# Will this change to a Trainium2 kernel pass its check?

The kernel runs 3 model parts in a row (w2v, aftf, olmo1) on the 8 cores of one Trainium2 chip. It is written with Tile and Bass and kept as a source tree under src/, which a build step joins into one file. The check builds it, runs it in the instruction-level simulator with the race detector on, and compares the outputs with a reference. The source before the change passes.

## The change

~~~diff
--- a/src/common/arena.py
+++ b/src/common/arena.py
@@ -47,6 +47,11 @@
     def turns(self, n, shape, dtype, name):
         places = [self._take(shape, dtype) for _ in range(n)]
         return Turns(lambda i: self.arena.sbuf.tile(shape, dtype, name=name, offset=places[i % n]))
+    def sub(self, size):
+        at = self.at
+        self.at += -(-size // ALIGN) * ALIGN
+        assert self.at <= self.end
+        return Space(self.arena, self.zone, at, self.at)
     def over(self):
         return Space(self.arena, self.zone, self.at, self.end)
 
--- a/src/common/mlp.py
+++ b/src/common/mlp.py
@@ -1,4 +1,5 @@
-from src.common.base import ACT, KT, P
+from src.common.base import ACT, BF16, F32, KT, P
+from src.common.section import Counter, free, section, wait
 from src.common.stream import row_tiles
 HID = 4096
 BLOCK = 512
@@ -12,37 +13,56 @@
     return loads
 class Pass:
     LEAD = 2
-    def __init__(self, env, blocks, h, b_up, acc, ups, hids, js=range(HID // BLOCK), cols=slice(None), release=True):
-        self.env, self.blocks, self.h, self.b_up, self.acc, self.cols = env, blocks, h, b_up, acc, cols
-        self.ups, self.hids, self.release, self.at, self.open = ups, hids, release, 0, {}
-        self.tiles = [j * TILES + i for j in js for i in range(TILES)]
+    def __init__(self, env, blocks, h, b_up, acc, banks, space, js=range(HID // BLOCK), cols=slice(None), release=True):
+        n = cols.stop - cols.start
+        self.env, self.blocks, self.h, self.b_up, self.acc, self.cols, self.release = env, blocks, h, b_up, acc, cols, release
+        self.tiles, self.at = [j * TILES + i for j in js for i in range(TILES)], 0
+        name = f"mlp{cols.start}_{self.tiles[0]}"
+        self.ups = [env.arena.bank(b, [P, n], F32, f"{name}_up{b}") for b in banks]
+        self.hids = [space.tile([P, n], BF16, f"{name}_hid{i}") for i in range(self.LEAD + 2)]
+        self.pe, self.act = Counter(env, f"{name}_pe"), Counter(env, f"{name}_act")
     def left(self):
         return len(self.tiles) + self.LEAD - self.at
-    def step(self, count=1):
-        for _ in range(min(count, self.left())):
-            if self.at < len(self.tiles):
-                self._up(self.tiles[self.at])
-            if self.at >= self.LEAD:
-                self._down(self.tiles[self.at - self.LEAD])
-            self.at += 1
     def run(self):
         self.step(self.left())
-        return self
-    def _up(self, t):
-        nc, (j, i), ps = self.env.nc, divmod(t, TILES), self.ups()
-        w = self.blocks[2 * j].view
+    def step(self, count):
+        steps, over = range(self.at, self.at + min(count, self.left())), []
+        self.at += len(steps)
+        self.gelu_at, self.touched = {}, []
+        with section(self.env, "mlp", self.pe, self.act) as done:
+            for n in steps:
+                if n < len(self.tiles):
+                    self._up(n)
+                if n >= self.LEAD:
+                    over += self._down(done, n - self.LEAD)
+            free(done, self.pe, [t for t in self.touched if not any(t is b.slot for b in over)])
+            if self.act.value:
+                free(done, self.act, [self.b_up[0]])
+        for block in over:
+            block.done()
+    def _up(self, n):
+        nc, t, ps, hid = self.env.nc, self.tiles[n], self.ups[n % len(self.ups)], self.hids[n % len(self.hids)]
+        (j, i), act = divmod(t, TILES), self.h[:, :, self.cols]
+        self.touched += [self.blocks[2 * j].slot, self.h, ps, hid]
+        wait(nc.tensor, self.act, self.gelu_at.get(n - len(self.ups)))
         for k in range(KT):
-            nc.tensor.matmul(ps[:], w[:, k, i * P : (i + 1) * P], self.h[:, k, :], start=k == 0, stop=k == KT - 1)
-        hid = self.open[t] = self.hids()
-        nc.scalar.activation(hid[:], ps[:], ACT.Gelu_apprx_tanh, bias=self.b_up[:, t : t + 1])
-    def _down(self, t):
-        nc, (j, i), hid = self.env.nc, divmod(t, TILES), self.open.pop(t)
-        w = self.blocks[2 * j + 1].view
+            w = self.blocks[2 * j].view[:, k, i * P : (i + 1) * P]
+            last = nc.tensor.matmul(ps[:], w, act[:, k, :], start=k == 0, stop=k == KT - 1)
+        wait(nc.scalar, self.pe, self.pe.up(last))
+        self.gelu_at[n] = self.act.up(nc.scalar.activation(hid[:], ps[:], ACT.Gelu_apprx_tanh, bias=self.b_up[1][:, t : t + 1]))
+    def _down(self, done, n):
+        nc, t, hid = self.env.nc, self.tiles[n], self.hids[n % len(self.hids)]
+        j, i = divmod(t, TILES)
+        self.touched += [self.blocks[2 * j + 1].slot, hid, *self.acc.held]
+        wait(nc.tensor, self.act, self.gelu_at.get(n))
         for m in range(KT):
             start = t == 0 and self.acc.opens_bank(m)
-            out = self.acc[m][:, self.cols]
-            nc.tensor.matmul(out, w[:, i, m * P : (m + 1) * P], hid[:], start=start, stop=t == HID_TILES - 1, skip_group_check=True)
-        if self.release and i == TILES - 1:
-            self.blocks[2 * j].done()
-            self.blocks[2 * j + 1].done()
+            w = self.blocks[2 * j + 1].view[:, i, m * P : (m + 1) * P]
+            last = nc.tensor.matmul(self.acc[m][:, self.cols], w, hid[:], start=start, stop=t == HID_TILES - 1, skip_group_check=True)
+        self.pe.up(last)
+        if not (self.release and i == TILES - 1):
+            return []
+        pair = self.blocks[2 * j : 2 * j + 2]
+        free(done, self.pe, [b.slot for b in pair if any(t is b.slot for t in self.touched)])
+        return pair
 
--- /dev/null
+++ b/src/common/section.py
@@ -0,0 +1,24 @@
+from contextlib import contextmanager
+class Counter:
+    def __init__(self, env, name):
+        self.sem, self.value = env.tc.alloc_semaphore(name), 0
+    def up(self, instruction):
+        instruction.then_inc(self.sem, 1)
+        self.value += 1
+        return self.value
+@contextmanager
+def section(env, name, *counters):
+    done = {}
+    for counter in counters:
+        counter.value = 0
+    with env.tc.tile_critical(name=name, done=done):
+        yield done
+def free(done, counter, tiles, value=None):
+    value = counter.value if value is None else value
+    if value:
+        held = done.setdefault((counter.sem, value), [])
+        held += [t for t in tiles if not any(t is h for h in held)]
+def wait(engine, counter, value):
+    if value is not None:
+        engine.wait_ge(counter.sem, value)
+
--- a/src/common/stream.py
+++ b/src/common/stream.py
@@ -4,7 +4,7 @@
 SLOT = 4096
 class Block:
     def __init__(self, stream, srcs):
-        self.stream, self.srcs, self.views, self.over = stream, srcs, None, False
+        self.stream, self.srcs, self.views, self.slot, self.over = stream, srcs, None, None, False
         assert all(s.shape[0] == P for s in srcs) and sum(s.shape[1] * s.shape[2] for s in srcs) <= SLOT
     @property
     def view(self):
@@ -30,6 +30,7 @@
         while self.loaded < min(upto, len(self.blocks)):
             block = self.blocks[self.loaded]
             slot, at, block.views = self.slots(), 0, []
+            block.slot = slot
             for src in block.srcs:
                 _, k, n = src.shape
                 block.views.append(slot[:, at : at + k * n].rearrange("p (k n) -> p k n", k=k))
--- a/src/schedule.py
+++ b/src/schedule.py
@@ -69,24 +69,23 @@
     z = tail.tile([P, KT, OWN], F32, "w2v_z")
     h2 = tail.tile([P, KT, OWN], BF16, "w2v_h2")
     y = env.hold.tile([P, KT, OWN], BF16, "y0")
-    every = slice(0, OWN)
-    hids = {c.stop: tail.turns(4, [P, c.stop - c.start], BF16, f"w2v_hid{c.start}_{c.stop}") for c in (NEXT, REST)}
+    next_hids, rest_hids = tail.sub(1024), tail.sub(1024)
     scratch = tail.over()
     zb = scratch.tile([P, KT, OWN], BF16, "w2v_zb")
     res = own.residual(env, scratch, *held["rows"])
     warm(env, 4, 3.0)
     own.out_project(env, w2v.w_o, lands.mix, res, z, zb)
-    wide_hids = scratch.turns(4, [P, OWN], BF16, "w2v_hid")
+    full_hids = scratch.sub(1536)
     own.norm(env, scratch, z, zb, h2)
     acc = Accumulators(env, (5, 6, 7), OWN, "w2v_acc")
-    def mlp(js, cols, hid, banks, release):
-        ups = arena.banks(banks, [P, cols.stop - cols.start], F32, "w2v_up_ps")
-        return Pass(env, w2v.mlp, h2[:, :, cols], env.cols["w2v_b_up"], acc, ups, hid, js, cols, release)
-    mlp(range(0, FULL), every, wide_hids, (0, 1, 2), True).run()
+    def mlp(js, cols, banks, space, release):
+        b_up = (env.cols.tiles["w2v"], env.cols["w2v_b_up"])
+        return Pass(env, w2v.mlp, h2, b_up, acc, banks, space, js, cols, release)
+    mlp(range(0, FULL), slice(0, OWN), (0, 1, 2), full_hids, True).run()
     own.add_bias(env, z)
-    mlp(range(FULL, 8), NEXT, hids[NEXT.stop], (0, 1, 2), False).run()
+    mlp(range(FULL, 8), NEXT, (0, 1, 2), next_hids, False).run()
     env.stream.pause()
-    rest = mlp(range(FULL, 8), REST, hids[REST.stop], (0, 1), True)
+    rest = mlp(range(FULL, 8), REST, (0, 1), rest_hids, True)
     output.add_up(env, acc, z, y, NEXT)
     x, a = y[:, :, NEXT], tail.over()
     load = tables.switch(env, tables.LOGEXP)
~~~

## Review

Nothing has been printed yet besides the change itself, which moves the MLP pass into a manually synchronised critical section with counters. What does src/schedule.py place in the tail region, and what runs before, during and after the MLP passes?

~~~text
$ cat -n src/schedule.py | sed -n '1,80p'
1	from contextlib import ExitStack
2	from src.aftf import config as aftf_config
3	from src.aftf import loads as aftf_loads
4	from src.aftf import own as aftf_own
5	from src.aftf.features import Features
6	from src.aftf.mlp import SharedMlp
7	from src.aftf.near import Near
8	from src.common import tables
9	from src.common.arena import SLOTS, Arena
10	from src.common.base import BF16, ENG, F32, KT, P
11	from src.common.columns import Columns
12	from src.common.consts import Consts
13	from src.common.env import Env
14	from src.common.exchange import session
15	from src.common.lands import FirstLands, LastLands, SecondLands
16	from src.common.mlp import Pass
17	from src.common.order import wait_for
18	from src.common.project import Accumulators
19	from src.common.rows import to_rows
20	from src.common.stream import SLOT, Stream
21	from src.common.warm import warm
22	from src.olmo1 import config as olmo1_config
23	from src.olmo1 import entry, finish, glu
24	from src.olmo1 import loads as olmo1_loads
25	from src.olmo1.fold import Fold
26	from src.w2v import config as w2v_config
27	from src.w2v import loads as w2v_loads
28	from src.w2v import output, own
29	from src.w2v.attend import attend
30	from src.w2v.config import FULL, NEXT, OWN, REST
31	def run(tc, ins, outs):
32	    with ExitStack() as st:
33	        env = Env(tc, tc.nc, ins, outs)
34	        env.arena = Arena(st, tc)
35	        env.hold = env.arena.space("hold")
36	        st.enter_context(tc.manual_schedule(engines={ENG.PE, ENG.SP, ENG.Activation, ENG.DVE}))
37	        env.consts, env.cols = Consts(env), Columns()
38	        env.stream = Stream(env, env.arena.space("ring").turns(SLOTS, [P, SLOT], BF16, "slot"))
39	        plan = env.stream.plan
40	        weights = (
41	            w2v_loads.Weights(plan(w2v_loads.loads(ins))),
42	            aftf_loads.Weights(plan(aftf_loads.loads(ins))),
43	            olmo1_loads.Weights(plan(olmo1_loads.loads(ins))),
44	        )
45	        lands = FirstLands(env)
46	        with session(env, lands, 3):
47	            state = first_part(env, weights, lands)
48	        lands = SecondLands(env)
49	        with session(env, lands, 5):
50	            state = second_part(env, weights, lands, state)
51	        lands = LastLands(env)
52	        with session(env, lands, 4):
53	            last_part(env, weights[2], lands, state)
54	def first_part(env, weights, lands):
55	    arena, (w2v, aftf, _) = env.arena, weights
56	    side = arena.space("lands", skip=12 * 1024)
57	    held = {}
58	    def more_loads():
59	        env.cols.load(env, env.hold, 6, "w2v", w2v_config.VECTORS, env.nc.gpsimd)
60	        env.cols.load(env, env.hold, 7, "rest", aftf_config.VECTORS + olmo1_config.VECTORS, env.nc.gpsimd)
61	        held["near"] = Near(env, side)
62	        held["rows"] = own.load_rows(env, side)
63	    attend(env, more_loads, w2v, lands.mix)
64	    env.cols.turn(env, "w2v")
65	    env.cols.turn(env, "rest")
66	    near = held["near"]
67	    near.exponentials()
68	    tail = arena.space("work")
69	    z = tail.tile([P, KT, OWN], F32, "w2v_z")
70	    h2 = tail.tile([P, KT, OWN], BF16, "w2v_h2")
71	    y = env.hold.tile([P, KT, OWN], BF16, "y0")
72	    every = slice(0, OWN)
73	    hids = {c.stop: tail.turns(4, [P, c.stop - c.start], BF16, f"w2v_hid{c.start}_{c.stop}") for c in (NEXT, REST)}
74	    scratch = tail.over()
75	    zb = scratch.tile([P, KT, OWN], BF16, "w2v_zb")
76	    res = own.residual(env, scratch, *held["rows"])
77	    warm(env, 4, 3.0)
78	    own.out_project(env, w2v.w_o, lands.mix, res, z, zb)
79	    wide_hids = scratch.turns(4, [P, OWN], BF16, "w2v_hid")
80	    own.norm(env, scratch, z, zb, h2)
~~~

The tail holds w2v_z, w2v_h2 and the hids before scratch. What do lines 80 to 150 of src/schedule.py do with the rest pass, its step calls and the blocks that it releases?

~~~text
$ cat -n src/schedule.py | sed -n '80,150p'
80	    own.norm(env, scratch, z, zb, h2)
81	    acc = Accumulators(env, (5, 6, 7), OWN, "w2v_acc")
82	    def mlp(js, cols, hid, banks, release):
83	        ups = arena.banks(banks, [P, cols.stop - cols.start], F32, "w2v_up_ps")
84	        return Pass(env, w2v.mlp, h2[:, :, cols], env.cols["w2v_b_up"], acc, ups, hid, js, cols, release)
85	    mlp(range(0, FULL), every, wide_hids, (0, 1, 2), True).run()
86	    own.add_bias(env, z)
87	    mlp(range(FULL, 8), NEXT, hids[NEXT.stop], (0, 1, 2), False).run()
88	    env.stream.pause()
89	    rest = mlp(range(FULL, 8), REST, hids[REST.stop], (0, 1), True)
90	    output.add_up(env, acc, z, y, NEXT)
91	    x, a = y[:, :, NEXT], tail.over()
92	    load = tables.switch(env, tables.LOGEXP)
93	    norm = aftf_own.first_norm(env, a, x)
94	    h = a.tile([P, KT, 64], BF16, "aftf_h")
95	    mix = a.tile([P, aftf_config.TOKENS], BF16, "aftf_mix")
96	    norm.mean()
97	    norm.variance(load, then=tables.GELU)
98	    aftf_own.gather_norm(env, norm, h, lands.h1)
99	    rest.step(4)
100	    near.turn()
101	    f = Features(env, a.over(), aftf, lands.h1, near.turned)
102	    f.biases()
103	    rest.step(6)
104	    f.keys()
105	    env.stream.more(3, f.last)
106	    f.values()
107	    f.turn_keys()
108	    f.denominator()
109	    f.gates()
110	    f.turn_values()
111	    f.mix(mix[:])
112	    env.links.scatter([(lands.mix1[:], mix[:])], "R p (S a) -> S p R a")
113	    rest.step(6)
114	    o = aftf_own.Own(env, a.over(), x, aftf.w_o, lands.mix1)
115	    o.project()
116	    def finish_rest():
117	        rest.run()
118	        output.add_up(env, acc, z, y, REST)
119	    return o, y, rest, finish_rest
120	def second_part(env, weights, lands, state):
121	    (_, aftf, olmo1), (o, y, rest, finish_rest) = weights, state
122	    fold = Fold(env, o.space, olmo1.glu)
123	    o.second_norm()
124	    flat = "p k t -> p (k t)"
125	    env.links.gather([(lands.h2[:].rearrange("p r k t -> p r (k t)"), o.h[:].rearrange(flat))], "R p f -> S p R f")
126	    finish_rest()
127	    m = SharedMlp(env, o.space.over(), aftf, lands.h2, env.cols["aftf_b_mup"])
128	    m.biases()
129	    warm(env, 4, 2.5)
130	    fold.step(16)
131	    env.stream.more(5, m.up(0))
132	    for i in range(1, aftf_config.HID_TILES):
133	        fold.step(4)
134	        m.up(i)
135	    for i in range(KT):
136	        m.down(i)
137	        fold.step(1)
138	    m.send(lands.share)
139	    warm(env, 2, 4.5)
140	    fold.step(16)
141	    y1 = env.hold.tile([P, KT, 64], BF16, "y1")
142	    m.add_up(lands.share, o.z, y1)
143	    space = env.arena.space("work")
144	    entry.norm_gather(env, space, y1, lands.unit)
145	    y1_rows = to_rows(env, space, 4, y1[:], 64, "y1")
146	    y0_rows = output.turn_rows(env, space, y)
147	    warm(env, 5, 2.0)
148	    fold.step(12)
149	    hid, first = glu.hidden(env, space, olmo1.glu, lands.unit)
150	    env.stream.resume(first)
~~~

Lines 99 to 118 of src/schedule.py step the rest pass by 4, 6, 6 and then the remainder. Line 30 takes FULL, NEXT, OWN and REST from src/w2v/config.py. What are they, so that the sizes 1024 and 1536 can be checked?

~~~text
$ cat -n src/w2v/config.py | sed -n '1,19p'
1	from src.common.base import P
2	TOKENS = 1280
3	TILES = TOKENS // P
4	SEG = 640
5	SEGS = TOKENS // SEG
6	SEG_TILES = SEG // P
7	E = 64
8	HEADS = 2
9	SCALE = 0.125
10	EPS = 1e-5
11	CHUNKS = ((0, 2), (2, 5))
12	HALF = SEG // 2
13	TAIL, EVEN, ODD = 32, 64, 64
14	OWN = TAIL + EVEN + ODD
15	REST = slice(0, TAIL + EVEN)
16	NEXT = slice(TAIL + EVEN, OWN)
17	HEAD_ROWS = 1024
18	FULL = 3
19	VECTORS = ["w2v_b_o", "w2v_g_m", "w2v_b_m", "w2v_b_up", "w2v_b_down"]
~~~

OWN is 32 + 64 + 64 = 160, NEXT spans 64 and REST 96 columns, so four hids take 1280, 512 and 768 bytes, inside 1536, 1024 and 1024. Which pages in docs describe the critical section, its done map and the resetting of its counters?

~~~text
$ grep -rnE 'tile_critical|done=|critical section' docs
(library or docs, not printed)
~~~

The grep named docs/trainium-docs/programming-models/02-tile.md, lines 118 to 160, as the page on critical sections with and without done. What is promised there about tiles under one key, about accesses that the keys do not cover and about counting from the entry?

~~~text
$ cat -n docs/trainium-docs/programming-models/02-tile.md | sed -n '114,168p'
(library or docs, not printed)
~~~

Lines 147 and 168 of 02-tile.md say that counting starts at the section's entry, and that a tile has to be finished by the value it is listed under. Hazards so far: gelu reads and writes that outlast the pe count of rest.step(4) and step(6); held banks 0 and 1; column tile lookup. The pe count of a partial rest step covers the last two gelus by nothing yet read. What does src/aftf/near.py put on PE and ACT between rest.step(4) and rest.step(6)?

~~~text
$ cat -n src/aftf/near.py | sed -n '1,25p'
1	from src.common.base import ACT, ALU, AX, BF16, F32, P
2	from src.common.stream import fetch
3	from src.aftf.config import TILES, TOKENS
4	class Near:
5	    def __init__(self, env, space):
6	        self.env = env
7	        self.pos = space.tile([P, TILES, TOKENS], BF16, "pos")
8	        self.rows = space.tile([P, TILES, TOKENS], BF16, "near_rows")
9	        self.top = space.tile([P, TILES], F32, "pos_top")
10	        self.turned = env.hold.tile([P, TILES, TOKENS], BF16, "near_t")
11	        src = env.ins["aftf_pos"][:, :].rearrange("(t p) r -> p t r", p=P)
12	        fetch(env, env.tc.alloc_semaphore("pos"), self.pos, [(self.pos[:], src)], env.nc.gpsimd)
13	    def exponentials(self):
14	        nc, near = self.env.nc, self.rows
15	        nc.vector.tensor_reduce(self.top[:], self.pos[:], axis=AX.X, op=ALU.max, negate=True)
16	        for t in range(TILES):
17	            nc.scalar.activation(near[:, t, :], self.pos[:, t, :], ACT.Exp, bias=self.top[:, t : t + 1])
18	        pattern = [[P, TILES], [-1, TOKENS]]
19	        nc.gpsimd.affine_select(near[:], near[:], pattern=pattern, compare_op=ALU.is_ge, fill=0.0, base=0, channel_multiplier=1)
20	    def turn(self):
21	        for r in range(TILES):
22	            ps = self.env.arena.bank(3 + r % 2, [P, TILES, P], BF16, "near_turn")
23	            for t in range(r, TILES):
24	                self.env.nc.tensor.transpose(ps[:, t, :], self.rows[:, t, r * P : (r + 1) * P], self.env.consts.identity[:])
25	            self.env.nc.vector.tensor_copy(self.turned[:, r, r * P :], ps[:, r:, :].rearrange("p t c -> p (t c)"))
~~~

src/aftf/near.py line 24 transposes on PE and line 25 copies on DVE with no ACT instruction in turn(). Features follows near.turn in src/schedule.py lines 100 to 111. Which engines and banks does src/aftf/features.py use in biases, keys, values and mix, and does PE there wait for ACT?

~~~text
$ cat -n src/aftf/features.py | sed -n '1,61p'
1	from src.common.base import ACT, ALU, AX, BF16, F32, KT, P
2	from src.common.norm import bias_through
3	from src.aftf.config import TILES, TOKENS
4	class Features:
5	    def __init__(self, env, space, weights, h, near_t):
6	        self.env, self.weights, self.h, self.near_t = env, weights, h, near_t
7	        flat = [P, TOKENS]
8	        self.heavy, self.held = space.tile(flat, BF16, "heavy"), space.tile(flat, BF16, "heavy_v")
9	        self.gate, self.gated, self.inv = (space.tile(flat, F32, n) for n in ("gate", "gated", "den_inv"))
10	        self.rows = {n: space.tile([P, TILES, P], BF16, f"{n}_rows") for n in ("num", "den")}
11	        self.columns = {n: space.tile([P, 1], F32, n) for n in ("k_top", "k_shift", "half_bq")}
12	    def biases(self):
13	        env, kvq = self.env, self.weights.kvq.views
14	        shift = env.hold.tile([P, KT], BF16, "aftf_shift_a")
15	        env.nc.vector.tensor_copy(shift[:], env.cols["aftf_b_a"])
16	        self.bias = env.hold.tile([P, 3], F32, "kvq_bias")
17	        bias_through(env, 4, lambda j, k: kvq[j][:, k, :], shift, env.cols["aftf_b_k", 3], self.bias[:], "kvq_bias")
18	    def _project(self, j, bank):
19	        ps = self.env.arena.bank(bank, [P, TOKENS], F32, f"aftf_proj{j}")
20	        for k in range(KT):
21	            self.last = self.env.nc.tensor.matmul(ps[:], self.weights.kvq.views[j][:, k, :], self.h[:, :, k, :], start=k == 0, stop=k == KT - 1)
22	        return ps
23	    def keys(self):
24	        nc, b, ps = self.env.nc, self.bias[:, 0:1], self._project(0, 3)
25	        top, shift = self.columns["k_top"], self.columns["k_shift"]
26	        nc.vector.tensor_reduce(top[:], ps[:], axis=AX.X, op=ALU.max)
27	        nc.vector.tensor_tensor(top[:], top[:], b, ALU.add)
28	        nc.vector.tensor_tensor(shift[:], b, top[:], ALU.subtract)
29	        nc.scalar.activation(self.heavy[:], ps[:], ACT.Exp, bias=shift[:])
30	    def values(self):
31	        ps = self._project(1, 2)
32	        self.env.nc.vector.scalar_tensor_tensor(self.held[:], ps[:], self.bias[:, 1:2], self.heavy[:], ALU.add, ALU.mult)
33	    def gates(self):
34	        nc, ps, half = self.env.nc, self._project(2, 3), self.columns["half_bq"]
35	        nc.gpsimd.tensor_scalar(half[:], self.bias[:, 2:3], 0.5, None, ALU.mult)
36	        nc.scalar.activation(self.gate[:], ps[:], ACT.Tanh, bias=half[:], scale=0.5)
37	        nc.gpsimd.tensor_scalar(self.gate[:], self.gate[:], 1.0, 0.5, ALU.add, ALU.mult)
38	        self.weights.kvq.done()
39	    def _turn(self, x, name, bank):
40	        ps = self.env.arena.bank(bank, [P, TILES, P], BF16, f"{name}_turn")
41	        for t in range(TILES):
42	            self.env.nc.tensor.transpose(ps[:, t, :], x[:, t * P : (t + 1) * P], self.env.consts.identity[:])
43	        return ps
44	    def turn_keys(self):
45	        den = self._turn(self.heavy, "den", 4)
46	        self.env.nc.vector.tensor_copy(self.rows["den"][:], den[:])
47	    def turn_values(self):
48	        num = self._turn(self.held, "num", 2)
49	        self.env.nc.scalar.copy(self.rows["num"][:], num[:])
50	    def _sum(self, name, bank):
51	        acc = self.env.arena.bank(bank, [P, TOKENS], F32, f"{name}_ps")
52	        for r in range(TILES):
53	            c = slice(r * P, TOKENS)
54	            self.env.nc.tensor.matmul(acc[:, c], self.rows[name][:, r, :], self.near_t[:, r, c], start=r == 0, stop=r == TILES - 1, skip_group_check=True)
55	        return acc
56	    def denominator(self):
57	        self.env.nc.vector.reciprocal(self.inv[:], self._sum("den", 4)[:])
58	    def mix(self, out):
59	        nc, num = self.env.nc, self._sum("num", 2)
60	        nc.vector.tensor_tensor(self.gated[:], num[:], self.gate[:], ALU.mult)
61	        nc.vector.tensor_tensor(out, self.gated[:], self.inv[:], ALU.mult)
~~~

src/aftf/features.py uses banks 2, 3 and 4, and biases() goes through bias_through. Does bias_through in src/common/norm.py put ACT in front of a PE wait?

~~~text
$ cat -n src/common/norm.py | sed -n '20,72p'
20	        self.last = last
21	        inverse_std(self.env, rstd[:], mv[:, :, 1], eps)
22	        return [(mv[:, i, 0:1], rstd[:, i : i + 1]) for i in range(self.pair)]
23	class FeatureNorm:
24	    def __init__(self, env, space, bank, z, zb, eps, name, gain=None, bias=None):
25	        self.env, self.z, self.zb, self.eps, self.n, self.gain, self.bias = env, z, zb, eps, z.shape[2], gain, bias
26	        wide = [P, KT, self.n]
27	        parts = 2 if self.n > P else 1
28	        self.parts = [slice(i * KT // parts, (i + 1) * KT // parts) for i in range(parts)]
29	        self.c = space.tile(wide, F32, f"{name}_centred")
30	        self.cg = self.c if gain is None else space.tile(wide, F32, f"{name}_gained")
31	        self.sq = space.tile(wide, BF16, f"{name}_square")
32	        self.rstd = space.tile([P, self.n], F32, f"{name}_rstd")
33	        self.stat = lambda what: env.arena.bank(bank, [P, self.n], F32, f"{name}_{what}")
34	    def _average(self, x, what):
35	        out = self.stat(what)
36	        for k in range(KT):
37	            self.env.nc.tensor.matmul(out[:], self.env.consts.mean[:], x[:, k, :], start=k == 0, stop=k == KT - 1)
38	        return out
39	    def _spread(self, row):
40	        return row.unsqueeze(1).broadcast_to([P, KT // len(self.parts), self.n])
41	    def mean(self, warm=None):
42	        nc, mean = self.env.nc, self._average(self.zb, "mean")
43	        for half in self.parts:
44	            nc.vector.tensor_tensor(self.c[:, half, :], self.z[:, half, :], self._spread(mean[:]), ALU.subtract)
45	            nc.scalar.activation(self.sq[:, half, :], self.c[:, half, :], ACT.Square)
46	        if warm:
47	            warm()
48	        for half in self.parts if self.gain is not None else ():
49	            g = self.gain[:, half].unsqueeze(2).broadcast_to([P, KT // len(self.parts), self.n])
50	            nc.vector.tensor_tensor(self.cg[:, half, :], self.c[:, half, :], g, ALU.mult)
51	    def variance(self, load=None, then=None):
52	        var = self._average(self.sq, "var")
53	        first, last = inverse_std(self.env, self.rstd[:], var[:], self.eps)
54	        if load is not None:
55	            keep_behind(self.env, first, load)
56	        return tables.switch(self.env, then, behind=last) if then else None
57	    def finish(self, out):
58	        nc = self.env.nc
59	        for half in self.parts:
60	            nc.vector.tensor_tensor(out[:, half, :], self.cg[:, half, :], self._spread(self.rstd[:]), ALU.mult)
61	        for k in range(KT if self.bias is not None else 0):
62	            if k < KT // 2:
63	                nc.scalar.activation(out[:, k, :], out[:, k, :], ACT.Identity, bias=self.bias[:, k : k + 1])
64	            else:
65	                nc.vector.tensor_scalar(out[:, k, :], out[:, k, :], self.bias[:, k : k + 1], None, ALU.add)
66	def bias_through(env, bank, weights, shift, own, out, name):
67	    tiles = out.shape[1]
68	    ps = env.arena.bank(bank, [P, tiles], F32, f"{name}_ps")
69	    for i in range(tiles):
70	        for k in range(KT):
71	            env.nc.tensor.matmul(ps[:, i : i + 1], weights(i, k), shift[:, k : k + 1], start=k == 0, stop=k == KT - 1)
72	    env.nc.vector.tensor_tensor(out, ps[:], own, ALU.add)
~~~

bias_through in src/common/norm.py lines 66 to 72 uses PE and DVE alone, so no ACT instruction in the lines read stands between rest.step(4) and the next PE step. Does src/common/columns.py keep a tiles map from which env.cols.tiles of w2v is a whole tile?

~~~text
$ cat -n src/common/columns.py | sed -n '1,28p'
1	from src.common.base import BF16, F32, P
2	from src.common.stream import fetch
3	class Columns:
4	    def __init__(self):
5	        self.views, self.places, self.tiles, self.staged = {}, {}, {}, {}
6	    def load(self, env, space, bank, group, names, queue):
7	        rows = {n: env.ins[n].shape[0] // P for n in names}
8	        total = sum(rows.values())
9	        assert total <= P, (group, total)
10	        turned = self.tiles[group] = env.hold.tile([P, total], F32, f"cols_{group}")
11	        stage = space.tile([total, P], BF16, f"rows_{group}")
12	        at, transfers = 0, []
13	        for n in names:
14	            transfers.append((stage[at : at + rows[n], :], env.ins[n][:].rearrange("(r c) -> r c", c=P)))
15	            self.views[n], self.places[n] = turned[:, at : at + rows[n]], (group, at)
16	            at += rows[n]
17	        fetch(env, env.tc.alloc_semaphore(f"cols_{group}"), stage, transfers, queue)
18	        self.staged[group] = (stage, turned, total, bank)
19	    def turn(self, env, group):
20	        nc, (stage, turned, total, bank) = env.nc, self.staged.pop(group)
21	        ps = env.arena.bank(bank, [P, total], BF16, f"turn_{group}")
22	        nc.tensor.transpose(ps[:], stage[:], env.consts.identity[:total, :total])
23	        nc.vector.tensor_copy(turned[:], ps[:])
24	    def __getitem__(self, name):
25	        if isinstance(name, tuple):
26	            group, at = self.places[name[0]]
27	            return self.tiles[group][:, at : at + name[1]]
28	        return self.views[name]
~~~

src/common/columns.py line 10 keeps the whole column tile in tiles[group], so the b_up key resolves to a tile. The held banks remain open. Which banks does src/aftf/own.py take, and where does ACT act before the last rest.run?

~~~text
$ cat -n src/aftf/own.py | sed -n '1,36p'
1	from src.common import tables
2	from src.common.base import ALU, BF16, F32, KT, P
3	from src.common.norm import FeatureNorm
4	from src.common.project import Accumulators, project
5	from src.aftf.config import EPS, OWN
6	def first_norm(env, space, x):
7	    return FeatureNorm(env, space, 3, x, x, EPS, "aftf_fn", env.cols["aftf_g_a"])
8	def gather_norm(env, norm, h, land):
9	    norm.finish(h)
10	    flat = "p k t -> p (k t)"
11	    env.links.gather([(land[:].rearrange("p r k t -> p r (k t)"), h[:].rearrange(flat))], "R p f -> S p R f")
12	class Own:
13	    def __init__(self, env, space, x, w_o, mix):
14	        self.env, self.space, self.w_o, self.own = env, space, w_o, mix
15	        wide = [P, KT, OWN]
16	        self.res, self.z = space.tile(wide, F32, "aftf_res"), space.tile(wide, F32, "aftf_z")
17	        self.zb, self.h = space.tile(wide, BF16, "aftf_zb"), space.tile(wide, BF16, "aftf_h2")
18	        env.nc.gpsimd.tensor_tensor(self.res[:], x, env.cols["aftf_b_o"].unsqueeze(2).broadcast_to(wide), ALU.add)
19	        cols = env.cols
20	        self.norm = FeatureNorm(env, space, 4, self.z[:], self.zb, EPS, "aftf_fn2", cols["aftf_g_m"])
21	    def project(self):
22	        nc = self.env.nc
23	        acc = Accumulators(self.env, (3,), OWN, "aftf_o_ps")
24	        last = project(self.env, acc, lambda k: self.w_o[k // 4].view[:, k % 4, :], lambda k: self.own[:, k, :])
25	        acc.drain(lambda ps, m: nc.vector.tensor_tensor(self.z[:, m, :], ps, self.res[:, m, :], ALU.add))
26	        nc.scalar.copy(self.zb[:], self.z[:])
27	        for block in self.w_o:
28	            block.done()
29	        return last
30	    def second_norm(self):
31	        cols, wide = self.env.cols, [P, KT, OWN]
32	        load = tables.switch(self.env, tables.LOGEXP)
33	        self.norm.mean()
34	        self.norm.variance(load, then=tables.GELU)
35	        self.norm.finish(self.h)
36	        self.env.nc.gpsimd.tensor_tensor(self.z[:], self.z[:], cols["aftf_b_mdown"].unsqueeze(2).broadcast_to(wide), ALU.add)
~~~

src/aftf/own.py showed ACT copying to zb in project() at line 26 and the norm of second_norm on PE afterwards, and banks 3 and 4, so held banks 0 and 1 stay clear there. By line 160 of 02-tile.md, drains stay (with a warning) where a tensor written by the context is missing from done=, and the section writes the acc tiles. Does acc.held in src/common/project.py hold those tiles themselves?

~~~text
$ cat -n src/common/project.py | sed -n '1,20p'
1	from src.common.base import BANK, F32, KT, P
2	class Accumulators:
3	    def __init__(self, env, numbers, n, name):
4	        self.n, self.per = n, BANK // n
5	        assert len(numbers) * self.per >= KT
6	        self.held = [env.arena.bank(b, [P, self.per, n], F32, f"{name}{i}") for i, b in enumerate(numbers)]
7	    def __getitem__(self, m):
8	        return self.held[m // self.per][:, m % self.per, :]
9	    def opens_bank(self, m):
10	        return m % self.per == 0
11	    def drain(self, fn):
12	        for i, bank in enumerate(self.held):
13	            m = slice(i * self.per, min((i + 1) * self.per, KT))
14	            if m.start < KT:
15	                fn(bank[:, : m.stop - m.start, :], m)
16	def project(env, acc, weights, act):
17	    for m in range(KT):
18	        for k in range(KT):
19	            last = env.nc.tensor.matmul(acc[m], weights(k)[:, m * P : (m + 1) * P], act(k), start=k == 0, stop=k == KT - 1)
20	    return last
~~~

acc.held in src/common/project.py line 6 holds the bank tiles themselves, so every tile of a partial rest section has a key. No order was therefore read between the last gelus of rest.step(4) and the PE matmuls opening rest.step(6).

## Verdict

1. The change makes each Pass.step one section with done=. Formerly Tile ordered every matmul and gelu; now hand-written waits do inside, and listed values across sections.
2. FULL and NEXT run whole: their last downs wait for the last gelu, so pe covers hids and banks.
3. rest.step(4) runs up 0 to 3 and down 0 and 1, the last waiting for gelu 1. ps and hid are freed under pe = 4 + 2 = 6, which PE can reach before gelus 2 and 3 have ended.
4. rest.step(6) empties gelu_at. up(4) writes ps[4 % 2 = 0], which gelu 2 reads, and down(2) reads hid[2], which gelu 2 writes; both waits get None. 02-tile.md line 168 leaves true values to the kernel.
5. Between them, near.turn and biases use PE and DVE (near.py 24-25, features.py 15, norm.py 71-72), so neither makes PE wait for gelu 2 or 3. At the second boundary turn_keys needs ACT's heavy; at the third, second_norm needs ACT's zb.
6. The hids fit: 1280, 512 and 768 bytes inside 1536, 1024 and 1024. Banks 0 and 1 have no other user in the lines read for that stretch.
7. Counts start at entry, each counter has one incrementing engine, and the column and acc tiles are whole. A deadlock looks unlikely. The risk that weighs most is step 4: data race.

Forecast: data race.

## The check

~~~text
tile_stack_w2v_aftf_olmo1.py: 40 modules, 1337 lines
E   concourse.bass_interp.WorkerRaceCondition: Worker process crashed during simulation: 1 (exit code 1), 2 (exit code 1), 3 (exit code 1), 4 (exit code 1), 5 (exit code 1), 6 (exit code 1), 7 (exit code 1), 8 (exit code 1)
E   Worker 1 raised bass_rust.PsumBankConflict: PSUM bank conflict (core 0): PE WRITE(mlp0_12_up0_2001) and the earlier Activation READ(mlp0_12_up0_2001) both use PSUM bank 0, partitions 0-31, and nothing orders them: the earlier instruction is Activation instruction #132 and engine PE is only synchronized with Activation instructions through #131. Two engines may not access one 2048-byte PSUM bank within the same 32-partition quadrant at the same time, reads included and whether or not their bytes overlap (here partitions 0-127 on Activation and 0-127 on PE): the bank is one single-ported RAM per partition and the hardware does not arbitrate. On trn2 the NEFF runs to completion and NRT reports TRAINIUM_NC_ERROR_TYPE_PSUM_COLLISION (NRT_EXEC_COMPLETED_WITH_ERR, code 1004), a colliding read can return corrupted data and a colliding Activation or DVE write is mostly dropped; measured for every pairing of a PE write, an Activation read or write and a DVE read or write in one block, clean across quadrants and across banks. Order the two with a semaphore wait, or put them on different ban
E   Prior Instruction I-2076 : ACT Activation wait:S[mlp0_12_pe]>=3 out=[dt.bfloat16@mlp0_12_hid2_2005_set:[[96, 128], [1, 96]]] in=[dt.float32@mlp0_12_up0_2001_set:[[96, 128], [1, 96]], dt.float32@cols_w2v_202_set+38:[[64, 128], [1, 1]], 1, 0] func=ActivationFunctionType.Gelu_apprx_tanh  update:S[mlp0_12_act]++1 layer=timed_kernel
E   Current Instruction I-2167 :  PE Matmult wait:S[mlp0_12_pe]>=6 out=[dt.float32@mlp0_12_up0_2001_set:[[96, 128], [1, 96]]] in=[dt.bfloat16@w2v_h2_1121_set:[[1280, 128], [1, 96]], dt.bfloat16@slot_497_set:[[4096, 128], [1, 128]]] start_tensor_calc=True stop_tensor_calc=False tile_size=(128, 128) tile_position=(0, 0)  layer=timed_kernel
E   Prior READ AP: PhysicalAccessPattern(ap=[[96, 128], [1, 96]], offset=0, dtype=dt.float32, dynamic_ap_info=None, memref='mlp0_12_up0_2001', memsetref='mlp0_12_up0_2001_set', shape_register=None, bass_ap=None)
E   Current WRITE AP: PhysicalAccessPattern(ap=[[96, 128], [1, 96]], offset=0, dtype=dt.float32, dynamic_ap_info=None, memref='mlp0_12_up0_2001', memsetref='mlp0_12_up0_2001_set', shape_register=None, bass_ap=None)
E   Prior Instruction Traceback:
E     File "test_sim_stack_w2v_aftf_olmo1.py", line 1161, in test_tile_stack_w2v_aftf_olmo1
E       _rtest()
E     File "test_sim_stack_w2v_aftf_olmo1.py", line 867, in test_tile_stack_w2v_aftf_olmo1
E       _ret = tile_stack_w2v_aftf_olmo1_kernel(tc, ins, outs)
E     File "src/main.py:6, in tile_stack_w2v_aftf_olmo1_kernel
E       schedule__run(tc, ins, outs)
E     File "src/schedule.py:47, in schedule__run
E       state = schedule__first_part(env, weights, lands)
E     File "src/schedule.py:98, in schedule__first_part
E       rest.step(4)
E     File "src/common/mlp.py:35, in step
E       self._up(n)
E     File "src/common/mlp.py:52, in _up
E       self.gelu_at[n] = self.act.up(nc.scalar.activation(hid[:], ps[:], common_base__ACT.Gelu_apprx_tanh, bias=self.b_up[1][:, t : t + 1]))
E   Current Instruction Traceback:
E     File "test_sim_stack_w2v_aftf_olmo1.py", line 1161, in test_tile_stack_w2v_aftf_olmo1
E       _rtest()
E     File "test_sim_stack_w2v_aftf_olmo1.py", line 867, in test_tile_stack_w2v_aftf_olmo1
E       _ret = tile_stack_w2v_aftf_olmo1_kernel(tc, ins, outs)
E     File "src/main.py:6, in tile_stack_w2v_aftf_olmo1_kernel
E       schedule__run(tc, ins, outs)
E     File "src/schedule.py:47, in schedule__run
E       state = schedule__first_part(env, weights, lands)
E     File "src/schedule.py:102, in schedule__first_part
E       rest.step(6)
E     File "src/common/mlp.py:35, in step
E       self._up(n)
E     File "src/common/mlp.py:50, in _up
E       last = nc.tensor.matmul(ps[:], w, act[:, k, :], start=k == 0, stop=k == common_base__KT - 1)
E   (The other workers' errors are in this exception's `raised`, and on stderr.)
1 failed
~~~

## Finding the cause

The message answers the question: PE's matmul into mlp0_12_up0 waits for pe >= 6 and nothing orders it with the earlier gelu, so Tile added no hidden order. By line 147 of 02-tile.md, a tile listed with more than one key counts as finished once each of those values has been reached. Does a second key under the act counter for the up banks and hids make the check pass?

PsumBankConflict names PE's write of mlp0_12_up0 in rest.step(6) and ACT's earlier gelu read of it in rest.step(4), writing hid2. Before the change Tile ordered both itself. Pass.step now lists ps and hid with free(done, self.pe, ...) alone, and only b_up under self.act. In step(4) pe ends at 4 ups + 2 downs = 6; gelu 2 needs pe >= 3, and down(1) waits only for gelu 1, so pe can reach 6 before gelus 2 and 3 end. step(6) empties gelu_at, so up(4), on bank 4 % 2 = 0, gets no wait from wait(); Tile adds the listed pe >= 6, PE's own count. near.turn and biases do not make PE wait for gelu 2 or 3. down(2) has the same gap on hid2.

~~~diff
--- a/src/common/mlp.py
+++ b/src/common/mlp.py
@@ -37,7 +37,7 @@
                     over += self._down(done, n - self.LEAD)
             free(done, self.pe, [t for t in self.touched if not any(t is b.slot for b in over)])
             if self.act.value:
-                free(done, self.act, [self.b_up[0]])
+                free(done, self.act, [self.b_up[0], *self.ups, *self.hids])
         for block in over:
             block.done()
     def _up(self, n):
~~~

The check likely passes: at entry to the next section, Tile makes up(4) and down(2) wait for act >= 4 of rest.step(4) as well as pe >= 6, and likewise at the other two boundaries. Sections, counters and order stay as the change made them.

~~~text
tile_stack_w2v_aftf_olmo1.py: 40 modules, 1337 lines
Relative error of output 0 in the simulator: 3.455e-03
Relative error of output 1 in the simulator: 4.429e-03
Relative error of output 2 in the simulator: 5.473e-03
1 passed
~~~

## Why

In src/common/mlp.py the changed Pass.step listed its up banks and hids in done= under the pe counter alone. In rest.step(4) pe reaches 6 with down(1), which waits for gelu 1, so gelus 2 and 3 may still be running. The next step empties gelu_at, so the first matmul into mlp0_12_up0 waited for mlp0_12_pe >= 6, and the run raised PsumBankConflict against ACT's earlier gelu read. Listing self.ups and self.hids under act as well made the check pass. That patch covered both kinds of tile, so the runs do not isolate the gap at hid2.

In these runs, PE's reuse of an up bank failed where only a pe value that could precede the end of ACT's gelu stood before it, and held where Tile's own ordering or an added act key put it behind that gelu.

Read before the verdict: src/schedule.py:1-80, src/schedule.py:80-150, src/w2v/config.py:1-19, docs/trainium-docs/programming-models/02-tile.md:114-168, src/aftf/near.py:1-25, src/aftf/features.py:1-61, src/common/norm.py:20-72, src/common/columns.py:1-28, src/aftf/own.py:1-36, src/common/project.py:1-20.
